# Will this change to a Trainium2 kernel pass its check?

The kernel runs 3 model parts in a row (jina, sd15, granite350) on the 8 cores of one Trainium2 chip. It is written with Tile and Bass and kept as a source tree under src/, which a build step joins into one file. The check builds it, runs it in the instruction-level simulator with the race detector on, and compares the outputs with a reference. The source before the change passes.

## The change

~~~diff
--- a/src/common/consts.py
+++ b/src/common/consts.py
@@ -1,6 +1,6 @@
 from types import SimpleNamespace
 import numpy as np
-from concourse import bass, mybir
+from concourse import mybir
 from src.common.arena import F32
 from src.common.section import Section
 ALU = mybir.AluOpType
@@ -8,40 +8,29 @@
     r = arena.consts
     c = SimpleNamespace()
     c.eye, c.ones = r.place("eye", [128, 128]), r.place("ones", [128, 128])
-    c.ramp = r.place("ramp", [128, 128], F32)
-    c.shift = r.place("shift", [128, 2], F32)
-    c.shift_row, c.own_row = r.place("shift_row", [1, 2], F32), r.place("own_row", [1, 5])
+    c.slope_row = r.place("slope_row", [1, 3])
     c.eps = {e: r.place(f"eps{e}", [128, 1], F32) for e in (1e-05, 1e-06)}
-    c.raw = [r.place(f"vec_raw{i}", [128, 128]) for i in range(2)]
-    c.vec = [r.place(f"vec{i}", [128, 128], F32) for i in range(2)]
+    c.raw = [r.place(f"vec_raw{i}", [128, 128]) for i in range(3)]
+    c.vec = [r.place(f"vec{i}", [128, n], F32) for i, n in enumerate((8, 128, 128))]
     return c
-def load_own(k):
-    c = k.const
-    shift = k.nc.inline_tensor(np.array([[0.0, 1.0], [-1.0, 0.0]], np.float32), name="parity_table")
-    k.stream.load("load_own", [
-        (c.shift_row, c.shift_row[:], shift[bass.ds(k.parity, 1), :]), (c.own_row, c.own_row[:, 0:3], k.ins["jina_slope"][:].unsqueeze(0)),
-    ])
-def spread_own(k, bank):
+def spread_slopes(k, bank):
     c, slope = k.const, k.jina.slope
-    with Section(k, "own", c.shift_row, c.own_row, c.ones, c.shift, slope, bank) as s:
-        d = s.dve(k.dve.tensor_copy(out=c.own_row[:, 3:5], in_=c.shift_row[:]))
-        k.pe.wait_ge(s.DVE, d)
-        n = s.pe(k.pe.matmul(bank[:, 0:5], lhsT=c.ones[0:1, :], rhs=c.own_row[:], start=True, stop=True))
+    with Section(k, "slopes", c.slope_row, c.ones, slope, bank) as s:
+        n = s.pe(k.pe.matmul(bank[:, 0:3], lhsT=c.ones[0:1, :], rhs=c.slope_row[:], start=True, stop=True))
         k.dve.wait_ge(s.PE, n)
         s.dve(k.dve.tensor_scalar(out=slope[:], in0=bank[:, 0:3], scalar1=-1.0, scalar2=None, op0=ALU.mult))
-        s.dve(k.dve.tensor_copy(out=c.shift[:], in_=bank[:, 3:5]))
 def make(k):
-    c = k.const
+    c, ramp = k.const, k.granite.shift
     with Section(k, "consts", *c.eps.values()) as s:
         d = s.dve(k.dve.memset(c.ones[:], 1.0))
         s.out(s.DVE, d, c.ones)
-        n = s.pool(k.pool.iota(c.ramp[:], [[1, 128]], base=0, channel_multiplier=-1, allow_small_or_imprecise_dtypes=True))
+        n = s.pool(k.pool.iota(ramp[:], [[1, 128]], base=0, channel_multiplier=-1, allow_small_or_imprecise_dtypes=True))
         for t in c.raw:
             d = s.dve(k.dve.memset(t[:], 0.0))
             s.out(s.DVE, d, t)
         k.dve.wait_ge(s.POOL, n)
-        d = s.dve(k.dve.tensor_scalar(out=c.eye[:], in0=c.ramp[:], scalar1=0.0, scalar2=None, op0=ALU.is_equal))
-        s.out(s.DVE, d, c.eye, c.ramp)
+        d = s.dve(k.dve.tensor_scalar(out=c.eye[:], in0=ramp[:], scalar1=0.0, scalar2=None, op0=ALU.is_equal))
+        s.out(s.DVE, d, c.eye, ramp)
         for e, t in c.eps.items():
             s.dve(k.dve.memset(t[:], e))
 
--- a/src/common/vectors.py
+++ b/src/common/vectors.py
@@ -1,9 +1,9 @@
 from src.common import mm
 from src.common.section import Section
 REPEATED = ("granite350_cos", "granite350_sin")
-def table(early, late):
+def table(*tiles):
     rows = {}
-    for tile, layer in enumerate((early, late)):
+    for tile, layer in enumerate(tiles):
         at = 0
         for name, widths in layer:
             rows[name] = (tile, at, widths)
@@ -27,9 +27,10 @@
 def make(k, tile, bank):
     c = k.const
     with Section(k, "vectors", c.raw[tile], c.eye, c.vec[tile], bank) as s:
-        n = s.pe(mm.turn(k, bank[:, 0:128], c.raw[tile][:], c.eye[:]))
+        cols = c.vec[tile].shape[1]
+        n = s.pe(mm.turn(k, bank[:, 0:cols], c.raw[tile][:], c.eye[:, 0:cols]))
         k.act.wait_ge(s.PE, n)
-        s.act(k.act.copy(out=c.vec[tile][:], in_=bank[:, 0:128]))
+        s.act(k.act.copy(out=c.vec[tile][:], in_=bank[:, 0:cols]))
 def tile_of(k, name):
     return k.const.vec[k.vec_rows[name][0]]
 def column(k, name, i=0, rows=128):
--- a/src/granite/keys.py
+++ b/src/granite/keys.py
@@ -30,7 +30,7 @@
 def rotation(k):
     t, c = k.granite, k.const
     cos, sin = (vectors.column(k, f"granite350_{x}") for x in ("cos", "sin"))
-    with Section(k, "g_rotation", t.rot, t.shift, t.q2, c.eye, c.vec[1]) as s:
+    with Section(k, "g_rotation", t.rot, t.shift, t.q2, c.eye, c.vec[2]) as s:
         d = s.dve(k.dve.tensor_scalar(out=t.shift[:], in0=t.shift[:], scalar1=sin, scalar2=None, op0=ALU.mult))
         k.dve.wait_ge(s.DVE, d)
         s.dve(k.dve.scalar_tensor_tensor(out=t.rot[:], in0=c.eye[:], scalar=cos, in1=t.shift[:], op0=ALU.mult, op1=ALU.add))
--- a/src/jina/attend.py
+++ b/src/jina/attend.py
@@ -4,17 +4,17 @@
 from src.common.section import Section
 ACT, ALU = mybir.ActivationFunctionType, mybir.AluOpType
 def gaps(k):
-    t, shift = k.jina, k.const.shift
-    with Section(k, "j_gaps", t.gap, shift) as s:
-        n = s.pool(k.pool.iota(t.gap[:], [[0, 2], [2, 640]], base=-512, channel_multiplier=-2, allow_small_or_imprecise_dtypes=True))
+    t = k.jina
+    with Section(k, "j_gaps", t.gap) as s:
+        n = s.pool(k.pool.iota(t.gap[:], [[1, 3], [2, 640]], base=-513, channel_multiplier=-2, allow_small_or_imprecise_dtypes=True))
         k.act.wait_ge(s.POOL, n)
-        for i in range(2):
-            s.act(k.act.activation(out=t.gap[:, i, :], in_=t.gap[:, i, :], func=ACT.Abs, bias=shift[:, i : i + 1]))
+        s.act(k.act.activation(out=t.gap[:], in_=t.gap[:], func=ACT.Abs))
 def biases(k):
     t = k.jina
+    gap = t.gap[:, bass.ds(1 - k.pool_parity, 2), :]
     with Section(k, "j_bias", t.gap, t.slope, *t.bias) as s:
         for c in range(3):
-            s.dve(k.dve.tensor_scalar(out=t.bias[c][:], in0=t.gap[:], scalar1=t.slope[:, c : c + 1], scalar2=None, op0=ALU.mult))
+            s.pool(k.pool.tensor_scalar(out=t.bias[c][:], in0=gap, scalar1=t.slope[:, c : c + 1], scalar2=None, op0=ALU.mult))
 def window(slot):
     return slice(256 - 128 * slot, 640 - 128 * slot)
 def units(p, first):
@@ -24,12 +24,11 @@
     ]
 def scores(k, u, bank):
     t = k.jina
-    rows = slice(64, 128) if u.c == 1 else slice(0, 64)
-    q, key = (t.q_c, t.k_c) if u.c == 2 else (t.q_ab, t.k_ab)
+    q, key = t.q[u.c], t.kq_c if u.c == 2 else t.k_ab
     cols = bass.ds(k.pe_parity * 384 + 128 * u.slot, 128) if u.c == 2 else slice(128 * u.slot, 128 * u.slot + 128)
     with Section(k, "j_scores", q, key, bank) as s:
         for lo, hi in ((0, 512), (512, 768)):
-            last = k.pe.matmul(bank[:, lo:hi], lhsT=q[rows, cols], rhs=key[rows, lo:hi], start=True, stop=True)
+            last = k.pe.matmul(bank[:, lo:hi], lhsT=q[:, cols], rhs=key[:, lo:hi], start=True, stop=True)
         s.pe(last)
 def weigh(k, u, bank):
     t, b = k.jina, u.b
@@ -62,18 +61,18 @@
         s.out(s.PE, n, t.p[b], diag)
 def mix(k, u):
     t, p, pt, half = k.jina, u.p, k.jina.pt[u.d], u.p.part.half
-    bank = k.ps.b6 if u.c == 2 else k.ps.b7
-    rows = slice(64, 128) if u.c == 1 else slice(0, 64)
-    out = bank[0:64, 384:512] if u.c == 2 else bank[rows, 0:128]
+    bank, at, first = ((k.ps.b7, 0, 0), (k.ps.b7, 128, 0), (k.ps.b6, 0, 128))[u.c]
     with Section(k, "j_mix", t.v, bank, *([k.const.vec[0], p.mix] if u.c else [])) as s:
-        n = s.pe(mm.acc(k, out, ((t.v[:, j, 64 * u.c : 64 * u.c + 64], pt[:, 128 * j : 128 * j + 128]) for j in range(6))))
+        v = lambda j: t.v[:, 192 * j + first : 192 * j + first + 128]
+        n = s.pe(mm.acc(k, bank[:, at : at + 128], ((v(j), pt[:, 128 * j : 128 * j + 128]) for j in range(6))))
         s.out(s.PE, n, pt)
         if u.c == 0:
             return
         blocks = 128 // half
         dst = p.mix[:, blocks * u.i : blocks * (u.i + 1), :]
-        split = lambda ap: ap.rearrange("p (s i) -> p s i", i=half)
         k.act.wait_ge(s.PE, n)
-        part, src, rows = (dst[:, :, 0:half], bank[:, 0:128], 128) if u.c == 1 else (dst[0:64, :, half : 2 * half], out, 64)
-        s.act(k.act.activation(out=part, in_=split(src), func=ACT.Identity, bias=vectors.column(k, "jina_b_v", u.c - 1, rows)))
+        low, high = slice(0, 64), slice(64, 128)
+        for rows, col, to, chunk in ((low, 0, 0, 0), (high, 128, 0, 0)) if u.c == 1 else ((low, 0, half, 1),):
+            src = bank[rows, col : col + 128].rearrange("p (s i) -> p s i", i=half)
+            s.act(k.act.activation(out=dst[rows, :, to : to + half], in_=src, func=ACT.Identity, bias=vectors.column(k, "jina_b_v", chunk)[rows]))
 
--- a/src/jina/config.py
+++ b/src/jina/config.py
@@ -9,8 +9,8 @@
     **{f"jina_b_{x}": (ALL,) for x in ("gate", "up")},
     "jina_w_down": (ALL, None),
 }
+HEAD_VECTORS = [(f"jina_b_{x}", (128, 64)) for x in "qkv"]
 VECTORS = [
-    *((f"jina_b_{x}", (128, 64)) for x in "qkv"),
     *((f"jina_{x}", (128,) * 6) for x in ("b_o", "g_a", "b_a", "b_down", "g_m", "b_m")),
     *((f"jina_b_{x}", (128,) * 3) for x in ("gate", "up")),
 ]
--- a/src/jina/load.py
+++ b/src/jina/load.py
@@ -6,6 +6,7 @@
 def keys(k):
     t, (_, _, wk), (_, _, wq) = k.jina, _weight(k, k.jina.wk, "k"), _weight(k, k.jina.wq, "q")
     k.stream.load("j_load_wk", [
+        (k.const.slope_row, k.const.slope_row[:], k.ins["jina_slope"][:].unsqueeze(0)),
         (t.wk, t.wk[:], wk[:, :, 0:128]), (t.wc, t.wc[:, :, 0:64], wk[:, :, 128:192]), (t.wc, t.wc[:, :, 64:128], wq[:, :, 128:192]),
     ], "act")
 def positions(k):
@@ -14,7 +15,7 @@
     k.stream.load("j_load_x", [(t.x[i], t.x[i][:], x[i // 3, i % 3]) for i in range(6)])
 def others(k):
     t, (_, _, wq) = k.jina, _weight(k, k.jina.wq, "q")
-    k.stream.load("j_load_wqv", [(t.wq, t.wq[:], wq[:, :, 0:128]), _weight(k, t.wv, "v")])
+    k.stream.load("j_load_wqv", [_weight(k, t.wv, "v"), (t.wq, t.wq[:], wq[:, :, 0:128])], "act")
 def own(k):
     t, ins = k.jina, k.ins
     loads, at = [], 0
--- a/src/jina/mixer.py
+++ b/src/jina/mixer.py
@@ -7,14 +7,20 @@
 def banks(k, p):
     return (k.ps.P1, k.ps.b6) if p.part.first == 0 else (k.ps.P0, k.ps.b5)
 def own_rows(k):
-    t, bank, eye = k.jina, k.ps.P1, k.const.eye
-    with Section(k, "j_own", t.xo, t.xo_t, bank, eye, k.const.vec[0]) as s:
-        for m in range(TILES):
-            last = mm.turn(k, bank[:, 128 * m : 128 * m + 96], t.xo[:, 128 * m : 128 * m + 128], eye[0:96, 0:96])
-        n = s.pe(last)
-        k.dve.wait_ge(s.PE, n)
-        view = bank[:, 0:768].rearrange("p (m r) -> p m r", m=TILES)[:, :, 0:96]
-        s.dve(k.dve.tensor_tensor(out=t.xo_t[:], in0=view, in1=vectors.columns(k, "jina_b_o", TILES, 96), op=ALU.add))
+    t, bank, eye = k.jina, k.ps.b6, k.const.eye
+    with Section(k, "j_own", t.xo, t.xo_t, bank, eye, k.const.vec[1]) as s:
+        for half in range(2):
+            if half:
+                k.pe.wait_ge(s.DVE, d)
+            for m in range(3):
+                at = 128 * (3 * half + m)
+                last = mm.turn(k, bank[:, 96 * m : 96 * m + 96], t.xo[:, at : at + 128], eye[0:96, 0:96])
+            n = s.pe(last)
+            k.dve.wait_ge(s.PE, n)
+            tiles = slice(3 * half, 3 * half + 3)
+            d = s.dve(k.dve.tensor_tensor(
+                out=t.xo_t[:, tiles], in0=bank[:, 0:288].rearrange("p (m r) -> p m r", m=3), in1=vectors.columns(k, "jina_b_o", TILES, 96)[:, tiles], op=ALU.add
+            ))
 def _added(k, s, p, n, base):
     rows = p.part.rows
     view = banks(k, p)[0][:, 0 : TILES * rows].rearrange("p (m r) -> p m r", m=TILES)
@@ -40,7 +46,7 @@
         gain=f"jina_g_{x}", bias=f"jina_b_{x}", eps=EPS, outs=outs,
     )
 def add_bias(k, p):
-    with Section(k, "j_bias_down", p.x1, k.const.vec[0]) as s:
+    with Section(k, "j_bias_down", p.x1, k.const.vec[1]) as s:
         s.dve(k.dve.tensor_tensor(out=p.x1[:], in0=p.x1[:], in1=vectors.columns(k, "jina_b_down", TILES, p.part.rows), op=ALU.add))
 def total(k, p):
     wide, _ = banks(k, p)
--- a/src/jina/plan.py
+++ b/src/jina/plan.py
@@ -12,6 +12,7 @@
     for p in (t.crit, t.rest):
         _rows(p, r)
         _feed(p, r)
+    t.gap = arena.region("jina_rows", t.crit.scratch).place("j_gap", [128, 3, 640], F32)
     t.xo = r.place("j_xo", [96, D])
     t.xo_t = r.place("j_xo_t", [128, TILES, 96], F32)
     t.y_s = r.place("s_y", [32, 640])
@@ -21,18 +22,13 @@
     t.x_t = r.place("j_x_t", [128, TILES, D])
     t.wk, t.wq, t.wc = (r.place(f"j_w{x}", [128, TILES, 128]) for x in "kqc")
     t.wv = r.place("j_wv", [128, TILES, 192])
-    at = r.used
-    t.gap = r.place("j_gap", [128, 2, 640], F32)
-    after, r.used = r.used, at
-    third = r.place("j_s2", [128, D], F32), r.place("j_p2", [128, D])
-    r.used = after
     t.slope = r.place("j_slope", [128, 3], F32)
     t.bias = [r.place(f"j_bias{c}", [128, 2, 640], F32) for c in range(3)]
-    t.k_ab, t.k_c = r.place("j_k_ab", [128, D]), r.place("j_k_c", [64, D])
-    t.q_ab, t.q_c = r.place("j_q_ab", [128, 384]), r.place("j_q_c", [64, D])
-    t.v = r.place("j_v", [128, 6, 192])
-    t.s = [*(r.place(f"j_s{i}", [128, D], F32) for i in range(2)), third[0]]
-    t.p = [*(r.place(f"j_p{i}", [128, D]) for i in range(2)), third[1]]
+    t.k_ab, t.kq_c = r.place("j_k_ab", [128, D]), r.place("j_kq_c", [128, D])
+    t.q = [r.place("j_q_a", [128, 384]), r.place("j_q_b", [128, 384]), r.place("j_q_c", [128, D])]
+    t.v = r.place("j_v", [128, 6 * 192 + 64])
+    t.s = [r.place(f"j_s{i}", [128, D], F32) for i in range(3)]
+    t.p = [r.place(f"j_p{i}", [128, D]) for i in range(3)]
     t.pt = [r.place(f"j_pt{i}", [128, D]) for i in range(2)]
     t.diag = [r.place(f"j_diag{i}", [128, 128]) for i in range(2)]
     t.low, t.sum, t.inv = ([r.place(f"j_{x}{i}", [128, 1], F32) for i in range(3)] for x in ("low", "sum", "inv"))
--- a/src/jina/qkv.py
+++ b/src/jina/qkv.py
@@ -2,62 +2,65 @@
 from src.common import mm, vectors
 from src.common.section import Section
 ACT, ALU = mybir.ActivationFunctionType, mybir.AluOpType
-def turn(k):
-    t = k.jina
-    with Section(k, "j_turn_x", *t.x, t.x_t, k.const.eye, k.ps.P0, k.ps.P1) as s:
-        _turn(k, s)
-def keys(k):
-    t = k.jina
-    with Section(k, "j_keys", t.x_t, t.wk, k.ps.P0) as s:
-        s.pe(_features(k, k.ps.P0, t.wk))
 def project(k):
+    t, ps, c = k.jina, k.ps, k.const
+    used = (*t.x, t.x_t, t.wk, t.wq, t.wc, t.wv, t.k_ab, t.kq_c, *t.q, t.v, c.eye, c.vec[0], ps.P0, ps.P1, ps.b4, ps.b5, ps.b6, ps.b7)
+    with Section(k, "j_qkv", *used) as s:
+        left = _turn(k, s, 0, None)
+        for i in range(6):
+            turned = left
+            if i < 5:
+                left = _turn(k, s, i + 1, turned)
+            else:
+                k.pe.wait_ge(s.ACT, turned[0])
+                k.pe.wait_ge(s.DVE, turned[1])
+            n = _block(k, s, i)
+            if i == 1 or i == 3:
+                k.act.wait_ge(s.PE, n)
+                s.act(k.act.copy(out=t.v[:, 192 * (i - 1) : 192 * (i + 1)], in_=(ps.b6 if i == 1 else ps.b7)[:, 0:384]))
+            if i == 3:
+                _leave(k, s, n, 0, 512)
+        mine = bass.ds(k.pe_parity * 384, 384)
+        q = s.pe(mm.acc(k, ps.b4[:, 0:384], ((t.wq[:, f, :], t.x_t[:, f, mine]) for f in range(6))))
+        _leave(k, s, n, 512, 768)
+        third = s.total[s.ACT]
+        s.act(k.act.copy(out=t.v[:, 960:1152], in_=ps.P1[:, 768:960]))
+        bias = lambda i, rows: vectors.column(k, "jina_b_q", i)[rows]
+        k.dve.wait_ge(s.PE, q)
+        for h, rows in enumerate((slice(0, 64), slice(64, 128))):
+            s.dve(k.dve.tensor_scalar(out=t.q[h][rows, :], in0=ps.b4[rows, 0:384], scalar1=bias(0, rows), scalar2=0.125, op0=ALU.add, op1=ALU.mult))
+        s.dve(k.dve.tensor_copy(out=t.v[:, 768:960], in_=ps.P0[:, 768:960]))
+        k.dve.wait_ge(s.ACT, third + 1)
+        s.dve(k.dve.tensor_scalar(out=t.q[2][0:64, :], in0=ps.P1[64:128, 0:768], scalar1=bias(1, slice(0, 64)), scalar2=0.125, op0=ALU.add, op1=ALU.mult))
+def _turn(k, s, i, left):
     t, ps = k.jina, k.ps
-    used = (t.x_t, t.wq, t.wc, t.k_ab, t.k_c, t.q_ab, t.q_c, k.const.vec[0], ps.P0, ps.P1, ps.b4)
-    with Section(k, "j_qkv", *used) as s:
-        _project(k, s)
-def _turn(k, s):
-    t, free = k.jina, []
-    for i in range(6):
-        bank = (k.ps.P0, k.ps.P1)[i % 2]
-        if i >= 2:
-            k.pe.wait_ge(*free[i - 2])
-        for f in range(6):
-            last = mm.turn(k, bank[:, 128 * f : 128 * f + 128], t.x[i][:, 128 * f : 128 * f + 128], k.const.eye[:])
+    if left:
+        k.pe.wait_ge(s.ACT, left[0])
+        k.pe.wait_ge(s.DVE, left[1])
+    at = slice(128 * i, 128 * i + 128)
+    for bank, first, count in ((ps.b4, 0, 4), (ps.b5, 4, 2)):
+        for f in range(count):
+            last = mm.turn(k, bank[:, 128 * f : 128 * f + 128], t.x[i][:, 128 * (first + f) : 128 * (first + f) + 128], k.const.eye[:])
         n = s.pe(last)
-        dst, src = t.x_t[:, :, 128 * i : 128 * i + 128], bank[:, 0:768].rearrange("p (f r) -> p f r", f=6)
-        if i % 2:
+        src = bank[:, 0 : 128 * count].rearrange("p (f r) -> p f r", f=count)
+        if first == 0:
             k.act.wait_ge(s.PE, n)
-            free.append((s.ACT, s.act(k.act.copy(out=dst, in_=src))))
+            a = s.act(k.act.copy(out=t.x_t[:, 0:4, at], in_=src))
         else:
             k.dve.wait_ge(s.PE, n)
-            free.append((s.DVE, s.dve(k.dve.tensor_copy(out=dst, in_=src))))
-def _features(k, ps, w):
-    t = k.jina
-    for a, b in ((0, 512), (512, 768)):
-        last = mm.acc(k, ps[:, a:b], ((w[:, f, :], t.x_t[:, f, a:b]) for f in range(6)))
-    return last
-def _project(k, s):
+            d = s.dve(k.dve.tensor_copy(out=t.x_t[:, 4:6, at], in_=src))
+    return a, d
+def _block(k, s, i):
     t, ps = k.jina, k.ps
-    col = lambda name, i, rows: vectors.column(k, name, i, rows)
-    s.dve(k.dve.tensor_scalar(out=t.k_ab[:], in0=ps.P0[:, 0:768], scalar1=col("jina_b_k", 0, 128), scalar2=None, op0=ALU.add))
-    mine = bass.ds(k.pe_parity * 384, 384)
-    n = s.pe(mm.acc(k, ps.b4[:, 0:384], ((t.wq[:, f, :], t.x_t[:, f, mine]) for f in range(6))))
+    at = slice(128 * i, 128 * i + 128)
+    for bank, w in ((ps.P0, t.wk), (ps.P1, t.wc)):
+        mm.acc(k, bank[:, at], ((w[:, f, :], t.x_t[:, f, at]) for f in range(6)))
+    bank, first = ((ps.b6, 0), (ps.b6, 192), (ps.b7, 0), (ps.b7, 192), (ps.P0, 768), (ps.P1, 768))[i]
+    return s.pe(mm.acc(k, bank[:, first : first + 192], ((t.x_t[:, f, at], t.wv[:, f, :]) for f in range(6))))
+def _leave(k, s, n, lo, hi):
+    t, ps = k.jina, k.ps
     k.dve.wait_ge(s.PE, n)
-    s.dve(k.dve.tensor_scalar(out=t.q_ab[:], in0=ps.b4[:, 0:384], scalar1=col("jina_b_q", 0, 128), scalar2=0.125, op0=ALU.add, op1=ALU.mult))
-    n = s.pe(_features(k, ps.P1, t.wc))
+    s.dve(k.dve.tensor_scalar(out=t.k_ab[:, lo:hi], in0=ps.P0[:, lo:hi], scalar1=vectors.column(k, "jina_b_k", 0), scalar2=None, op0=ALU.add))
     k.act.wait_ge(s.PE, n)
-    s.act(k.act.activation(out=t.k_c[:], in_=ps.P1[0:64, 0:768], func=ACT.Identity, bias=col("jina_b_k", 1, 64)))
-    k.dve.wait_ge(s.PE, n)
-    s.dve(k.dve.tensor_scalar(out=t.q_c[:], in0=ps.P1[64:128, 0:768], scalar1=col("jina_b_q", 1, 64), scalar2=0.125, op0=ALU.add, op1=ALU.mult))
-def values(k):
-    t, ps = k.jina, k.ps
-    banks = (ps.b6, ps.b7, ps.b5)
-    with Section(k, "j_values", t.x_t, t.wv, t.v, *banks) as s:
-        for i, bank in enumerate(banks):
-            for j in range(2):
-                block = slice(128 * (2 * i + j), 128 * (2 * i + j) + 128)
-                last = mm.acc(k, bank[:, 192 * j : 192 * j + 192], ((t.x_t[:, f, block], t.wv[:, f, :]) for f in range(6)))
-            n = s.pe(last)
-            k.act.wait_ge(s.PE, n)
-            s.act(k.act.copy(out=t.v[:, 2 * i : 2 * i + 2, :].rearrange("p a c -> p (a c)"), in_=bank[:, 0:384]))
+    s.act(k.act.activation(out=t.kq_c[:, lo:hi], in_=ps.P1[:, lo:hi], func=ACT.Identity, bias=vectors.column(k, "jina_b_k", 1)))
 
--- a/src/schedule.py
+++ b/src/schedule.py
@@ -28,7 +28,7 @@
     k.jina = j_plan.place(k.arena)
     k.sd15 = s_plan.place(k.arena, k.jina)
     k.granite = g_plan.place(k.arena, k.jina)
-    k.vec_rows = vectors.table(jina.VECTORS, sd15.VECTORS + granite.VECTORS)
+    k.vec_rows = vectors.table(jina.HEAD_VECTORS, jina.VECTORS, sd15.VECTORS + granite.VECTORS)
     with tc.manual_schedule():
         _begin(k)
         _jina(k)
@@ -41,36 +41,31 @@
 def _begin(k):
     name = lambda layer: [n for n, _ in layer]
     t, ps = k.jina, k.ps
+    k.pe_parity, k.pool_parity = (e.snap(e.partition_id() & 1) for e in (k.pe, k.pool))
     j_load.keys(k)
+    j_load.positions(k)
+    vectors.load(k, name(jina.HEAD_VECTORS), "act")
+    j_load.others(k)
     consts.make(k)
-    k.dve.memset(k.sd15.wcq[:, :, 640:688], 0.0)
-    k.dve.memset(t.wo_c[64:128], 0.0)
+    for view in (t.q[0][64:128], t.q[1][0:64], t.q[2][64:128], t.v[:, 1152:1216], t.wo_c[64:128], k.sd15.wcq[:, :, 640:688]):
+        k.dve.memset(view, 0.0)
     for p in (t.crit, t.rest):
         k.dve.memset(p.mix[:], 0.0)
-    k.pe_parity = k.pe.snap(k.pe.partition_id() & 1)
-    j_load.positions(k)
+    j_attend.gaps(k)
+    ffn.table(k, ffn.LOGS)
+    vectors.load(k, name(jina.VECTORS), "sp")
     k.pid = k.sp.partition_id()
-    k.parity = k.sp.snap(k.pid & 1)
-    consts.load_own(k)
-    j_load.others(k)
-    vectors.load(k, name(jina.VECTORS)[:3], "act")
-    ffn.table(k, ffn.LOGS)
-    warm(k, ps.b7, 4)
-    vectors.load(k, name(jina.VECTORS)[3:], "sp")
-    j_qkv.turn(k)
-    j_qkv.keys(k)
-    consts.spread_own(k, ps.b6)
-    j_attend.gaps(k)
-    vectors.make(k, 0, ps.b7)
     j_load.own(k)
     s_load.memory(k)
     s_load.own(k, None)
     vectors.load(k, name(sd15.VECTORS + granite.VECTORS), "sp")
     g_keys.shift_table(k)
     s_load.cross(k, None)
+    consts.spread_slopes(k, ps.b6)
+    vectors.make(k, 0, ps.b7)
+    j_attend.biases(k)
     j_qkv.project(k)
-    j_attend.biases(k)
-    j_mixer.own_rows(k)
+    vectors.make(k, 1, ps.b7)
 def _keys(k):
     next(k.keys)
 def _drip(k, n):
@@ -86,8 +81,8 @@
             j_attend.scores(k, u[n + 1], pair[(n + 1) % 2])
         if n < 9:
             j_attend.weigh(k, u[n], pair[n % 2])
-        if n == 0:
-            j_qkv.values(k)
+        if n == 1:
+            j_mixer.own_rows(k)
         if n == 7:
             g_load.past_keys(k, 0, token.drop(k))
         if 1 <= n < 10:
@@ -117,7 +112,7 @@
     exchange.scatter(k, crit.sums[:], crit.all[:])
     s_memory.make(k)
     exchange.gather(k, k.sd15.cross[:], k.sd15.pack[:], "side")
-    vectors.make(k, 1, ps.b4)
+    vectors.make(k, 2, ps.b4)
     j_mixer.total(k, crit)
     g_load.queries(k, 0, token.drop(k))
     _norm(k, j_mixer.job(k, crit, "m"), lambda: warm(k, ps.P1, 3, 512))
--- a/src/sd15/cross.py
+++ b/src/sd15/cross.py
@@ -21,7 +21,7 @@
     )
 def add_bias(k, name):
     t = k.sd15
-    with Section(k, "s_bias", t.x, k.const.vec[1]) as s:
+    with Section(k, "s_bias", t.x, k.const.vec[2]) as s:
         s.dve(k.dve.tensor_tensor(out=t.x[:], in0=t.x[:], in1=vectors.columns(k, name, TILES, ROWS), op=ALU.add))
 def total(k):
     t, bank = k.sd15, k.ps.P1
--- a/src/sd15/own.py
+++ b/src/sd15/own.py
@@ -13,7 +13,7 @@
     )
 def residual(k, y0):
     t = k.sd15
-    with Section(k, "s_residual", y0, t.x, k.const.vec[1]) as s:
+    with Section(k, "s_residual", y0, t.x, k.const.vec[2]) as s:
         s.dve(k.dve.tensor_tensor(out=t.x[:], in0=y0[:, 0:TILES, :], in1=vectors.columns(k, "sd15_b_o", TILES, ROWS), op=ALU.add))
 def _every(k):
     return k.sd15.all[:, :, 0 : TILES * ROWS].rearrange("p r (m i) -> p m r i", m=TILES)
~~~

## Review

The change moves Jina tiles, splits the bias vectors over three tiles and reorders engine work. In src/jina/plan.py the change moves j_gap into crit.scratch. Which tiles precede and follow each placement, and what is crit.scratch?

~~~text
$ cat -n src/jina/plan.py | sed -n '1,56p'
1	from types import SimpleNamespace
2	from src.common.arena import F32
3	from src.jina.config import CRIT, D, HIDDEN, REST, TILES
4	def place(arena):
5	    t = SimpleNamespace(crit=SimpleNamespace(part=CRIT), rest=SimpleNamespace(part=REST))
6	    _attention(t, arena.region("jina_attn"))
7	    w = arena.region("jina_weights")
8	    t.wo_ab, t.wo_c = (w.place(f"j_wo_{x}", [128, 4, D]) for x in ("ab", "c"))
9	    t.w_gate, t.w_up = (w.place(f"j_w_{x}", [128, TILES, HIDDEN]) for x in ("gate", "up"))
10	    t.w_down = w.place("j_w_down", [128, HIDDEN // 128, D])
11	    r = arena.region("jina_rows")
12	    for p in (t.crit, t.rest):
13	        _rows(p, r)
14	        _feed(p, r)
15	    t.xo = r.place("j_xo", [96, D])
16	    t.xo_t = r.place("j_xo_t", [128, TILES, 96], F32)
17	    t.y_s = r.place("s_y", [32, 640])
18	    return t
19	def _attention(t, r):
20	    t.x = [r.place(f"j_x{i}", [128, D]) for i in range(6)]
21	    t.x_t = r.place("j_x_t", [128, TILES, D])
22	    t.wk, t.wq, t.wc = (r.place(f"j_w{x}", [128, TILES, 128]) for x in "kqc")
23	    t.wv = r.place("j_wv", [128, TILES, 192])
24	    at = r.used
25	    t.gap = r.place("j_gap", [128, 2, 640], F32)
26	    after, r.used = r.used, at
27	    third = r.place("j_s2", [128, D], F32), r.place("j_p2", [128, D])
28	    r.used = after
29	    t.slope = r.place("j_slope", [128, 3], F32)
30	    t.bias = [r.place(f"j_bias{c}", [128, 2, 640], F32) for c in range(3)]
31	    t.k_ab, t.k_c = r.place("j_k_ab", [128, D]), r.place("j_k_c", [64, D])
32	    t.q_ab, t.q_c = r.place("j_q_ab", [128, 384]), r.place("j_q_c", [64, D])
33	    t.v = r.place("j_v", [128, 6, 192])
34	    t.s = [*(r.place(f"j_s{i}", [128, D], F32) for i in range(2)), third[0]]
35	    t.p = [*(r.place(f"j_p{i}", [128, D]) for i in range(2)), third[1]]
36	    t.pt = [r.place(f"j_pt{i}", [128, D]) for i in range(2)]
37	    t.diag = [r.place(f"j_diag{i}", [128, 128]) for i in range(2)]
38	    t.low, t.sum, t.inv = ([r.place(f"j_{x}{i}", [128, 1], F32) for i in range(3)] for x in ("low", "sum", "inv"))
39	def _rows(p, r):
40	    n, rows = p.part.name, p.part.rows
41	    p.mix = r.place(f"j_mix_{n}", [128, 8, rows])
42	    p.mix_in = r.place(f"j_mix_in_{n}", [128, 8, rows])
43	    p.x1 = r.place(f"j_x1_{n}", [128, TILES, rows], F32)
44	    p.x1_b = r.place(f"j_x1_b_{n}", [128, TILES, rows])
45	    p.all = r.place(f"j_all_{n}", [128, 8, TILES * rows])
46	    p.sums = r.place(f"j_sums_{n}", [128, 8, TILES * rows])
47	    p.y_t = r.place(f"j_y_t_{n}", [128, TILES, rows])
48	    p.y = r.place(f"j_y_{n}", [rows, D])
49	    p.z, p.c, p.w = (r.place(f"j_{x}_{n}", [128, TILES, rows], F32) for x in "zcw")
50	    p.z_b, p.q = (r.place(f"j_{x}_{n}", [128, TILES, rows]) for x in ("z_b", "q"))
51	    p.r = r.place(f"j_r_{n}", [128, 2, rows], F32)
52	def _feed(p, r):
53	    n, rows = p.part.name, p.part.count
54	    p.scratch = r.used
55	    p.big = [[r.place(f"j_f{i}{j}_{n}", [128, rows], F32) for i in range(3)] for j in range(2 if rows == 256 else 1)]
56	    p.hid = [r.place(f"j_hid{m}_{n}", [128, rows]) for m in range(3)]
~~~

src/schedule.py calls the steps of the kernel one after another. In what order do the steps of the changed begin phase run before the change?

~~~text
$ cat -n src/schedule.py | sed -n '1,80p'
1	from src.common import consts, exchange, ffn, norm, rows_out, token, vectors
2	from src.common.ctx import Ctx
3	from src.common.warm import warm
4	from src.granite import attend as g_attend
5	from src.granite import config as granite
6	from src.granite import feed as g_feed
7	from src.granite import keys as g_keys
8	from src.granite import load as g_load
9	from src.granite import plan as g_plan
10	from src.granite import project as g_project
11	from src.jina import attend as j_attend
12	from src.jina import config as jina
13	from src.jina import load as j_load
14	from src.jina import mixer as j_mixer
15	from src.jina import plan as j_plan
16	from src.jina import qkv as j_qkv
17	from src.sd15 import config as sd15
18	from src.sd15 import cross as s_cross
19	from src.sd15 import feed as s_feed
20	from src.sd15 import load as s_load
21	from src.sd15 import memory as s_memory
22	from src.sd15 import own as s_own
23	from src.sd15 import plan as s_plan
24	FLAT = "p m r -> p (m r)"
25	def run(tc, ins, outs):
26	    k = Ctx(tc, ins, outs)
27	    k.const = consts.place(k.arena)
28	    k.jina = j_plan.place(k.arena)
29	    k.sd15 = s_plan.place(k.arena, k.jina)
30	    k.granite = g_plan.place(k.arena, k.jina)
31	    k.vec_rows = vectors.table(jina.VECTORS, sd15.VECTORS + granite.VECTORS)
32	    with tc.manual_schedule():
33	        _begin(k)
34	        _jina(k)
35	        _sd15(k)
36	        _granite(k)
37	def _norm(k, job, gap):
38	    norm.center(k, job)
39	    gap()
40	    norm.finish(k, job)
41	def _begin(k):
42	    name = lambda layer: [n for n, _ in layer]
43	    t, ps = k.jina, k.ps
44	    j_load.keys(k)
45	    consts.make(k)
46	    k.dve.memset(k.sd15.wcq[:, :, 640:688], 0.0)
47	    k.dve.memset(t.wo_c[64:128], 0.0)
48	    for p in (t.crit, t.rest):
49	        k.dve.memset(p.mix[:], 0.0)
50	    k.pe_parity = k.pe.snap(k.pe.partition_id() & 1)
51	    j_load.positions(k)
52	    k.pid = k.sp.partition_id()
53	    k.parity = k.sp.snap(k.pid & 1)
54	    consts.load_own(k)
55	    j_load.others(k)
56	    vectors.load(k, name(jina.VECTORS)[:3], "act")
57	    ffn.table(k, ffn.LOGS)
58	    warm(k, ps.b7, 4)
59	    vectors.load(k, name(jina.VECTORS)[3:], "sp")
60	    j_qkv.turn(k)
61	    j_qkv.keys(k)
62	    consts.spread_own(k, ps.b6)
63	    j_attend.gaps(k)
64	    vectors.make(k, 0, ps.b7)
65	    j_load.own(k)
66	    s_load.memory(k)
67	    s_load.own(k, None)
68	    vectors.load(k, name(sd15.VECTORS + granite.VECTORS), "sp")
69	    g_keys.shift_table(k)
70	    s_load.cross(k, None)
71	    j_qkv.project(k)
72	    j_attend.biases(k)
73	    j_mixer.own_rows(k)
74	def _keys(k):
75	    next(k.keys)
76	def _drip(k, n):
77	    for _ in range(n):
78	        next(k.drip, None)
79	def _attention(k):
80	    crit, rest = k.jina.crit, k.jina.rest
~~~

The change places j_gap over crit.scratch, so a hazard: gap overrunning scratch into rest.mix. What are the sizes of CRIT and REST?

~~~text
$ cat -n src/jina/config.py | sed -n '1,22p'
1	HEADS4, ALL = ("core_a", "core_b"), ("core_a", "core_b", "hbm")
2	D, TILES, HIDDEN, HEAD = 768, 6, 384, 64
3	EPS = 1e-05
4	SHARDS = {
5	    **{f"jina_w_{x}": (None, HEADS4) for x in "qkv"},
6	    **{f"jina_b_{x}": (HEADS4,) for x in "qkv"},
7	    "jina_slope": (HEADS4,),
8	    **{f"jina_w_{x}": (None, ALL) for x in ("gate", "up")},
9	    **{f"jina_b_{x}": (ALL,) for x in ("gate", "up")},
10	    "jina_w_down": (ALL, None),
11	}
12	VECTORS = [
13	    *((f"jina_b_{x}", (128, 64)) for x in "qkv"),
14	    *((f"jina_{x}", (128,) * 6) for x in ("b_o", "g_a", "b_a", "b_down", "g_m", "b_m")),
15	    *((f"jina_b_{x}", (128,) * 3) for x in ("gate", "up")),
16	]
17	class Part:
18	    def __init__(self, name, first, count, slots):
19	        self.name, self.first, self.count, self.slots = name, first, count, slots
20	        self.rows, self.half = count // 8, count // 16
21	CRIT = Part("crit", 0, 256, (0,))
22	REST = Part("rest", 256, 512, (1, 2))
~~~

CRIT has count 256, so big is 2*3*256*4 = 6144 bytes and hid 3*256*2 = 1536, together 7680, equal to j_gap's 3*640*4 = 7680: no overrun into rest.mix. How do the vectors load and get read?

~~~text
$ cat -n src/common/vectors.py | sed -n '1,40p'
1	from src.common import mm
2	from src.common.section import Section
3	REPEATED = ("granite350_cos", "granite350_sin")
4	def table(early, late):
5	    rows = {}
6	    for tile, layer in enumerate((early, late)):
7	        at = 0
8	        for name, widths in layer:
9	            rows[name] = (tile, at, widths)
10	            at += len(widths)
11	        assert at <= 128, at
12	    return rows
13	def load(k, names, queue):
14	    loads = []
15	    for name in names:
16	        tile, at, widths = k.vec_rows[name]
17	        raw, src, done = k.const.raw[tile], k.ins[name], 0
18	        if name in REPEATED:
19	            loads.append((raw, raw[at : at + 1, :].rearrange("a (i w) -> a i w", w=32), src[:, :].unsqueeze(1).to_broadcast([1, 4, 32])))
20	        elif len(set(widths)) == 1:
21	            loads.append((raw, raw[at : at + len(widths), 0 : widths[0]], src[:].rearrange("(a w) -> a w", w=widths[0])))
22	        else:
23	            for i, w in enumerate(widths):
24	                loads.append((raw, raw[at + i : at + i + 1, 0:w], src[done : done + w].unsqueeze(0)))
25	                done += w
26	    k.stream.load("load_vectors", loads, queue)
27	def make(k, tile, bank):
28	    c = k.const
29	    with Section(k, "vectors", c.raw[tile], c.eye, c.vec[tile], bank) as s:
30	        n = s.pe(mm.turn(k, bank[:, 0:128], c.raw[tile][:], c.eye[:]))
31	        k.act.wait_ge(s.PE, n)
32	        s.act(k.act.copy(out=c.vec[tile][:], in_=bank[:, 0:128]))
33	def tile_of(k, name):
34	    return k.const.vec[k.vec_rows[name][0]]
35	def column(k, name, i=0, rows=128):
36	    tile, at, _ = k.vec_rows[name]
37	    return k.const.vec[tile][0:rows, at + i : at + i + 1]
38	def columns(k, name, count, n):
39	    tile, at, _ = k.vec_rows[name]
40	    return k.const.vec[tile][:, at : at + count].unsqueeze(2).to_broadcast([128, count, n])
~~~

vectors.load fills raw[0], yet the changed _begin puts that load ahead of consts.make, which memsets each raw tile to 0: a new hazard that the load is overwritten or races. How does Section order accesses, and what does out do?

~~~text
$ cat -n src/common/section.py | sed -n '1,27p'
1	class Section:
2	    def __init__(self, k, name, *used):
3	        self.used, self.ended, self.done, self.total = used, [], {}, {}
4	        self.PE, self.ACT, self.DVE, self.POOL = k.sems
5	        self._body = k.tc.tile_critical(name=name, done=self.done)
6	    def __enter__(self):
7	        self._body.__enter__()
8	        return self
9	    def __exit__(self, kind, *rest):
10	        if kind is None:
11	            for sem, n in self.total.items():
12	                self.done.setdefault((sem, n), []).extend(t[:] for t in self.used)
13	        return self._body.__exit__(kind, *rest)
14	    def out(self, sem, count, *tensors):
15	        self.done.setdefault((sem, count), []).extend(t[:] for t in tensors)
16	    def _count(self, sem, inst):
17	        inst.then_inc(sem, 1)
18	        self.total[sem] = self.total.get(sem, 0) + 1
19	        return self.total[sem]
20	    def pe(self, inst):
21	        return self._count(self.PE, inst)
22	    def act(self, inst):
23	        return self._count(self.ACT, inst)
24	    def dve(self, inst):
25	        return self._count(self.DVE, inst)
26	    def pool(self, inst):
27	        return self._count(self.POOL, inst)
~~~

Those Section lines set how waits and releases are formed. How does the stream issue loads, on which queue, and what orders a load against a DVE memset of the same tile in the same phase?

~~~text
$ cat -n src/common/stream.py | sed -n '1,30p'
1	def blocks(tensor, dst, src, width=256):
2	    n = dst.shape[-1]
3	    cut = lambda ap, a: ap[:, a : min(n, a + width)] if len(ap.shape) == 2 else ap[:, :, a : min(n, a + width)]
4	    return [(tensor, cut(dst, a), cut(src, a)) for a in range(0, n, width)]
5	class Stream:
6	    def __init__(self, k):
7	        self.k = k
8	        self.rings = {"sp": [k.tc.alloc_semaphore(f"load_sp{i}") for i in range(10)], "act": [k.tc.alloc_semaphore(f"load_act{i}") for i in range(6)]}
9	        self.turn = {"sp": 0, "act": 0}
10	    def load(self, name, loads, queue="sp", after=None):
11	        ring, done, total, own = self.rings[queue], {}, {}, {}
12	        engine = {"sp": self.k.sp, "act": self.k.act}[queue]
13	        if after is not None:
14	            engine.keepalive_nop([engine.lower_ap(after[:])])
15	        with self.k.tc.tile_critical(name=name, done=done):
16	            for tensor, dst, src in loads:
17	                if tensor.name not in own:
18	                    own[tensor.name] = ring[self.turn[queue] % len(ring)], tensor
19	                    self.turn[queue] += 1
20	                    sem = own[tensor.name][0]
21	                    if sem in total:
22	                        engine.wait_ge(sem, total[sem])
23	                sem = own[tensor.name][0]
24	                engine.dma_start(out=dst, in_=src).then_inc(sem, 16)
25	                total[sem] = total.get(sem, 0) + 16
26	            last = {}
27	            for sem, tensor in own.values():
28	                last.setdefault(sem, []).append(tensor)
29	            for sem, tensors in last.items():
30	                done[(sem, total[sem])] = [t[:] for t in tensors]
~~~

The stream lines show how a load is tied to tiles. consts.make memsets every c.raw tile and names it through s.out, so the open question is how Tile orders that memset against the earlier raw[0] load. Which docs lines describe tile_critical, done and manual_schedule?

~~~text
$ grep -rnE 'tile_critical|manual_schedule' docs
(library or docs, not printed)
~~~

The grep pointed to docs/trainium-docs/programming-models/02-tile.md, lines 118 to 194, for critical sections and manual order. What does a section wait for at its start, and which later uses does a done entry release?

~~~text
$ cat -n docs/trainium-docs/programming-models/02-tile.md | sed -n '114,192p'
(library or docs, not printed)
~~~

The Tile page (02-tile.md, line 153) has each instruction in a section with done= held back until what came before on the tensors it touches is finished, so the raw[0] memset likely follows the load and zeroes it. Back to j_gap: which tiles does sd15/plan.py place under it?

~~~text
$ cat -n src/sd15/plan.py | sed -n '1,33p'
1	from types import SimpleNamespace
2	from src.common.arena import F32
3	from src.sd15.config import D, HEADS, KEYS, MEM, ROWS, TILES, WIDTH
4	def place(arena, jina):
5	    t = SimpleNamespace(all=jina.crit.all, sums=jina.crit.sums, big=jina.crit.big, hid=jina.crit.hid, y=jina.y_s)
6	    w = arena.region("sd15_weights")
7	    t.wcq = w.place("s_wcq", [128, TILES, D + 48])
8	    t.wco = w.place("s_wco", [WIDTH, HEADS, D])
9	    t.wq, t.wk, t.wv = (w.place(f"s_w{x}", [128, TILES, WIDTH]) for x in "qkv")
10	    t.wo = w.place("s_wo", [WIDTH, D])
11	    t.w_gate, t.w_up = (w.place(f"s_w_{x}", [128, TILES, 320]) for x in ("gate", "up"))
12	    t.w_down = w.place("s_w_down", [128, 3, D])
13	    m = arena.region("jina_rows", jina.rest.scratch)
14	    t.mem, t.mem_t = m.place("s_mem", [128, 768]), m.place("s_mem_t", [128, 6, 128])
15	    t.wck, t.wcv = (m.place(f"s_wc{x}", [128, 6, WIDTH]) for x in "kv")
16	    t.pack = m.place("s_pack", [128, MEM + WIDTH])
17	    t.cross = arena.consts.place("s_cross", [128, 8, MEM + WIDTH])
18	    _rows(t, arena.region("sd15_rows"))
19	    _attention(t, arena.region("jina_rows", jina.crit.scratch))
20	    return t
21	def _attention(t, r):
22	    t.qk, t.v_t = r.place("s_qk", [WIDTH, 2 * KEYS]), r.place("s_v_t", [WIDTH, KEYS])
23	    t.v = r.place("s_v", [128, 2, WIDTH])
24	    t.p, t.pt = r.place("s_p", [128, 2, KEYS]), r.place("s_pt", [128, 2, KEYS])
25	    t.mix = r.place("s_mix", [WIDTH, KEYS])
26	def _rows(t, r):
27	    t.x = r.place("s_x", [128, TILES, ROWS], F32)
28	    t.c, t.w = (r.place(f"s_{x}", [128, TILES, ROWS], F32) for x in "cw")
29	    t.h, t.q, t.z_b, t.y_t = (r.place(f"s_{x}", [128, TILES, ROWS]) for x in ("h", "q", "z_b", "y_t"))
30	    t.r = r.place("s_r", [128, 2, ROWS], F32)
31	    t.diag = [r.place(f"s_diag{i}", [128, 128]) for i in range(2)]
32	    t.low, t.neg, t.sum, t.inv = (r.place(f"s_{x}", [128, 2], F32) for x in ("low", "neg", "sum", "inv"))
33	    t.cross_q, t.cross_mix = (r.place(f"s_cross_{x}", [WIDTH, HEADS * ROWS]) for x in ("q", "mix"))
~~~

The SD15 placement above shows what lies from crit.scratch. Which of these tiles do the early loads of the begin phase fill, and could one fall between the gap iota and the bias reads?

~~~text
$ cat -n src/sd15/load.py | sed -n '1,22p'
1	from src.common.stream import blocks
2	TILED = "(t p) c -> p t c"
3	def memory(k):
4	    t, ins = k.sd15, k.ins
5	    loads = [(t.mem, t.mem[:], ins["sd15_mem"][:, :])]
6	    loads += [(w, w[:], ins[f"sd15_w_{x}"][:, :].rearrange(TILED, p=128)) for w, x in ((t.wck, "ck"), (t.wcv, "cv"))]
7	    k.stream.load("s_load_memory", loads)
8	def _weight(k, w, x):
9	    return w, w[:], k.ins[f"sd15_w_{x}"][:, :].rearrange(TILED, p=128)
10	def own(k, after):
11	    t = k.sd15
12	    k.stream.load("s_load_own", [*(_weight(k, w, x) for w, x in ((t.wq, "q"), (t.wk, "k"), (t.wv, "v"))), (t.wo, t.wo[:], k.ins["sd15_w_o"][:, :])], after=after)
13	def cross(k, after):
14	    t, (_, _, cq) = k.sd15, _weight(k, k.sd15.wcq, "cq")
15	    co = k.ins["sd15_w_co"][:, :].rearrange("(h e) c -> e h c", h=8)
16	    k.stream.load("s_load_cross", blocks(t.wcq, t.wcq[:, :, 0:640], cq) + blocks(t.wco, t.wco[:], co), after=after)
17	def feed(k, after):
18	    t, down = k.sd15, k.ins["sd15_w_down"]
19	    loads = [*blocks(*_weight(k, t.w_gate, "gate")), *blocks(*_weight(k, t.w_up, "up"))]
20	    loads += blocks(t.w_down, t.w_down[:, 0:2, :], down[0:256, :].rearrange(TILED, p=128))
21	    loads += blocks(t.w_down, t.w_down[0:64, 2, :], down[256:320, :])
22	    k.stream.load("s_load_feed", loads, after=after)
~~~

The SD15 load lines above decide which tiles are filled early. Does reference.py use jina_b_q, jina_b_k and jina_b_v, and how are inputs drawn?

~~~text
$ cat -n reference.py | sed -n '1,80p'
1	"""3 layers in a row; each one after the first takes a block of the output before it, and every output is returned.
2	1. One jina-bert-v2 layer on 768 positions.
3	2. One SD-1.5 transformer block layer on 256 positions, attending to 128 source positions.
4	3. One Granite-4.0-350M layer, one new token for each of 128 sequences with a cache of 256.
5	"""
6	import jax
7	import jax.numpy as jnp
8	kernel_name = 'stack_jina_sd15_granite350'
9	
10	def _draw(key, shape, scale, shift):
11	    return (shift + scale * jax.random.normal(key, shape, jnp.float32)).astype(jnp.bfloat16)
12	
13	def _angles(first, count, width, base):
14	    steps = base ** (-jnp.arange(0, width, 2, dtype=jnp.float32) / width)
15	    return jnp.arange(first, first + count, dtype=jnp.float32)[:, None] * steps[None, :]
16	
17	def setup_inputs():
18	    ks = jax.random.split(jax.random.key(0), 58)
19	    return {'jina_x': _draw(ks[0], (768, 768), 1.0, 0.0), 'jina_w_q': _draw(ks[1], (768, 768), 0.04691, 0.0), 'jina_b_q': _draw(ks[2], (768,), 0.1, 0.0), 'jina_w_k': _draw(ks[3], (768, 768), 0.04691, 0.0), 'jina_b_k': _draw(ks[4], (768,), 0.1, 0.0), 'jina_w_v': _draw(ks[5], (768, 768), 0.036084, 0.0), 'jina_b_v': _draw(ks[6], (768,), 0.1, 0.0), 'jina_w_o': _draw(ks[7], (768, 768), 0.072169, 0.0), 'jina_b_o': _draw(ks[8], (768,), 0.1, 0.0), 'jina_g_a': _draw(ks[9], (768,), 0.1, 1.0), 'jina_b_a': _draw(ks[10], (768,), 0.1, 0.0), 'jina_w_gate': _draw(ks[11], (768, 3072), 0.036084, 0.0), 'jina_b_gate': _draw(ks[12], (3072,), 0.1, 0.0), 'jina_w_up': _draw(ks[13], (768, 3072), 0.036084, 0.0), 'jina_b_up': _draw(ks[14], (3072,), 0.1, 0.0), 'jina_w_down': _draw(ks[15], (3072, 768), 0.018042, 0.0), 'jina_b_down': _draw(ks[16], (768,), 0.1, 0.0), 'jina_g_m': _draw(ks[17], (768,), 0.1, 1.0), 'ji
20	
21	def _ln(v, gain, bias, eps):
22	    c = v - jnp.mean(v, axis=-1, keepdims=True)
23	    return c * jax.lax.rsqrt(jnp.mean(c * c, axis=-1, keepdims=True) + eps) * gain + bias
24	
25	def _rms(v, gain, eps):
26	    return v * jax.lax.rsqrt(jnp.mean(v * v, axis=-1, keepdims=True) + eps) * gain
27	
28	def _turn_granite350(v, cos, sin):
29	    n = cos.shape[-1]
30	    lo, hi, rest = (v[..., :n].copy(), v[..., n:2 * n].copy(), v[..., 2 * n:].copy())
31	    return jnp.concatenate([lo * cos - hi * sin, hi * cos + lo * sin, rest], axis=-1)
32	
33	def _jina(x, w_q, b_q, w_k, b_k, w_v, b_v, w_o, b_o, g_a, b_a, w_gate, b_gate, w_up, b_up, w_down, b_down, g_m, b_m, slope):
34	    x, w_q, b_q, w_k, b_k, w_v, b_v, w_o, b_o, g_a, b_a, w_gate, b_gate, w_up, b_up, w_down, b_down, g_m, b_m, slope = (a.astype(jnp.float32) for a in (x, w_q, b_q, w_k, b_k, w_v, b_v, w_o, b_o, g_a, b_a, w_gate, b_gate, w_up, b_up, w_down, b_down, g_m, b_m, slope))
35	    q = (x @ w_q + b_q).reshape(768, 12, 1, 64)
36	    k = (x @ w_k + b_k).reshape(768, 12, 64)
37	    val = (x @ w_v + b_v).reshape(768, 12, 64)
38	    s = jnp.einsum('tkge,rke->kgtr', q, k) * 0.125
39	    gap = jnp.arange(768)[:, None] - jnp.arange(768)[None, :]
40	    s = s - slope.reshape(12, 1, 1, 1) * jnp.abs(gap).astype(jnp.float32)
41	    mix = jnp.einsum('kgtr,rke->tkge', jax.nn.softmax(s, axis=-1), val).reshape(768, 768)
42	    y = mix @ w_o + b_o
43	    x = _ln(x + y, g_a, b_a, 1e-05)
44	    hid = jax.nn.gelu(x @ w_gate + b_gate, approximate=True) * (x @ w_up + b_up)
45	    y = hid @ w_down + b_down
46	    x = _ln(x + y, g_m, b_m, 1e-05)
47	    return x.astype(jnp.bfloat16)
48	
49	def _sd15(x, mem, g_a, b_a, w_q, w_k, w_v, w_o, b_o, g_c, b_c, w_cq, w_ck, w_cv, w_co, b_co, g_m, b_m, w_gate, b_gate, w_up, b_up, w_down, b_down):
50	    x, mem, g_a, b_a, w_q, w_k, w_v, w_o, b_o, g_c, b_c, w_cq, w_ck, w_cv, w_co, b_co, g_m, b_m, w_gate, b_gate, w_up, b_up, w_down, b_down = (a.astype(jnp.float32) for a in (x, mem, g_a, b_a, w_q, w_k, w_v, w_o, b_o, g_c, b_c, w_cq, w_ck, w_cv, w_co, b_co, g_m, b_m, w_gate, b_gate, w_up, b_up, w_down, b_down))
51	    h = _ln(x, g_a, b_a, 1e-05)
52	    q = (h @ w_q).reshape(256, 8, 1, 80)
53	    k = (h @ w_k).reshape(256, 8, 80)
54	    val = (h @ w_v).reshape(256, 8, 80)
55	    s = jnp.einsum('tkge,rke->kgtr', q, k) * 0.111803399
56	    mix = jnp.einsum('kgtr,rke->tkge', jax.nn.softmax(s, axis=-1), val).reshape(256, 640)
57	    y = mix @ w_o + b_o
58	    x = x + y
59	    h = _ln(x, g_c, b_c, 1e-05)
60	    q = (h @ w_cq).reshape(256, 8, 1, 80)
61	    k = (mem @ w_ck).reshape(128, 8, 80)
62	    val = (mem @ w_cv).reshape(128, 8, 80)
63	    s = jnp.einsum('tkge,rke->kgtr', q, k) * 0.111803399
64	    mix = jnp.einsum('kgtr,rke->tkge', jax.nn.softmax(s, axis=-1), val).reshape(256, 640)
65	    y = mix @ w_co + b_co
66	    x = x + y
67	    h = _ln(x, g_m, b_m, 1e-05)
68	    hid = jax.nn.gelu(h @ w_gate + b_gate, approximate=True) * (h @ w_up + b_up)
69	    y = hid @ w_down + b_down
70	    x = x + y
71	    return x.astype(jnp.bfloat16)
72	
73	def _granite350(x, g_a, w_q, w_k, w_v, k_past, v_past, w_o, g_m, w_gate, w_up, w_down, cos, sin):
74	    x, g_a, w_q, w_k, w_v, k_past, v_past, w_o, g_m, w_gate, w_up, w_down, cos, sin = (a.astype(jnp.float32) for a in (x, g_a, w_q, w_k, w_v, k_past, v_past, w_o, g_m, w_gate, w_up, w_down, cos, sin))
75	    h = _rms(x, g_a, 1e-06)
76	    q = (h @ w_q).reshape(128, 4, 4, 64)
77	    k = (h @ w_k).reshape(128, 4, 64)
78	    val = (h @ w_v).reshape(128, 4, 64)
79	    q = _turn_granite350(q, cos[:, None, None, :], sin[:, None, None, :])
80	    k = _turn_granite350(k, cos[:, None, :], sin[:, None, :])
~~~

reference.py line 19 draws jina_b_q, jina_b_k and jina_b_v with scale 0.1, so zeroed biases differ from it. Line 153 of 02-tile.md, on sections with done=, covers a memset that comes after a load of the same tile. Does the check report wrong values in the Jina output?

## Verdict

1. The change loads the Jina head biases, which go to raw[0] and vec[0], before consts.make. In the old src/schedule.py, consts.make stood at line 45 and that load at line 56, so the zeroing came first.
2. The changed consts.make still memsets each raw tile to 0. Both stand in sections with done=, where by the Tile page an instruction is held back until what came before on the tensors it touches is finished, so DVE waits for the load and then erases it. No race or cycle follows from that order.
3. vectors.make(0) then turns zeros into vec[0]. The q, k and v biases all become 0, whereas reference.py line 19 draws them with scale 0.1. The result is finite and wrong; the tolerance was not seen, but the missing v bias likely exceeds it.
4. j_gap takes 3*640*4 = 7680 bytes at crit.scratch; big and hid take 6144 + 1536 = 7680, so rest.mix is untouched. The SD15 loads read do not fill the attention tiles placed there.
5. The gap slice from 1 - parity gives offsets (0, 1) or (-1, 0), as the old table did. Whether the build accepts its bounds is open but weighs less.
6. In j_qkv, PE waits for both copies before it reuses b4 and b5, and the P0, P1, b6 and b7 readers wait on PE counts. The zeroed q halves and v tail keep padded products finite.
7. The erased biases weigh most.

Forecast: wrong values.

## The check

~~~text
tile_stack_jina_sd15_granite350.py: 36 modules, 1509 lines
Relative error of output 0 in the simulator: 1.841e-01
Relative error of output 1 in the simulator: 3.377e-01
Relative error of output 2 in the simulator: 3.423e-01
E   AssertionError: relative error 1.841180e-01 > 2e-2 in output 0
E   assert 0.18411800900312256 < 0.02
1 failed
~~~

## Finding the cause

The check reported wrong values: relative error 0.184 against a limit of 2e-2 in output 0, and the errors of outputs 1 and 2 follow. Where exactly do consts.make and the head vector load stand in the changed src/schedule.py?

~~~text
$ cat -n src/schedule.py | sed -n '41,70p'
41	def _begin(k):
42	    name = lambda layer: [n for n, _ in layer]
43	    t, ps = k.jina, k.ps
44	    k.pe_parity, k.pool_parity = (e.snap(e.partition_id() & 1) for e in (k.pe, k.pool))
45	    j_load.keys(k)
46	    j_load.positions(k)
47	    vectors.load(k, name(jina.HEAD_VECTORS), "act")
48	    j_load.others(k)
49	    consts.make(k)
50	    for view in (t.q[0][64:128], t.q[1][0:64], t.q[2][64:128], t.v[:, 1152:1216], t.wo_c[64:128], k.sd15.wcq[:, :, 640:688]):
51	        k.dve.memset(view, 0.0)
52	    for p in (t.crit, t.rest):
53	        k.dve.memset(p.mix[:], 0.0)
54	    j_attend.gaps(k)
55	    ffn.table(k, ffn.LOGS)
56	    vectors.load(k, name(jina.VECTORS), "sp")
57	    k.pid = k.sp.partition_id()
58	    j_load.own(k)
59	    s_load.memory(k)
60	    s_load.own(k, None)
61	    vectors.load(k, name(sd15.VECTORS + granite.VECTORS), "sp")
62	    g_keys.shift_table(k)
63	    s_load.cross(k, None)
64	    consts.spread_slopes(k, ps.b6)
65	    vectors.make(k, 0, ps.b7)
66	    j_attend.biases(k)
67	    j_qkv.project(k)
68	    vectors.make(k, 1, ps.b7)
69	def _keys(k):
70	    next(k.keys)
~~~

Lines 47 and 49 answer it: the head vector load stands before consts.make, which still memsets each c.raw tile, while the loads at lines 56 and 61 stand after it. Does placing consts.make ahead of line 47 bring the three outputs within 2e-2?

The message reports a relative error of 0.184 in output 0, the Jina output, against a limit of 2e-2; outputs 1 and 2 take a block of the output before them. The change put vectors.load of HEAD_VECTORS at line 47 of src/schedule.py, ahead of consts.make at line 49. consts.make memsets each tile of c.raw to 0, raw[0] included. Both stand in sections with done=, and the load is the earlier one: the load of the q, k and v biases lands first, the DVE memset waits for it and then erases it. vectors.make(k, 0, ps.b7) at line 65 turns those zeros into vec[0], so the attention runs without its biases, which reference.py line 19 draws with scale 0.1. In the old source consts.make stood before every vector load in _begin.

~~~diff
--- a/src/schedule.py
+++ b/src/schedule.py
@@ -44,9 +44,9 @@
     k.pe_parity, k.pool_parity = (e.snap(e.partition_id() & 1) for e in (k.pe, k.pool))
     j_load.keys(k)
     j_load.positions(k)
+    consts.make(k)
     vectors.load(k, name(jina.HEAD_VECTORS), "act")
     j_load.others(k)
-    consts.make(k)
     for view in (t.q[0][64:128], t.q[1][0:64], t.q[2][64:128], t.v[:, 1152:1216], t.wo_c[64:128], k.sd15.wcq[:, :, 640:688]):
         k.dve.memset(view, 0.0)
     for p in (t.crit, t.rest):
~~~

The check likely passes. The memset of raw[0] now precedes the load, so the load waits for DVE and the six bias rows survive into vec[0]. The error of output 0 should fall below 2e-2, and outputs 1 and 2 should follow, since nothing else found in the change alters values.

~~~text
tile_stack_jina_sd15_granite350.py: 36 modules, 1509 lines
Relative error of output 0 in the simulator: 3.979e-03
Relative error of output 1 in the simulator: 7.113e-03
Relative error of output 2 in the simulator: 7.384e-03
1 passed
~~~

The fix was run again with one part left out at a time (lines of the changed kernel):
- src/schedule.py:47: needed; without it: E   concourse.bass_interp.WorkerFailure: Worker process crashed during simulation: 1 (exit code 1), 2 (exit code 1), 3 (exit code 1), 4 (exit code 1), 5 (exit code 1), 6 (exit code 1), 7 (exit code 1)
- src/schedule.py:49: needed; without it: E   AssertionError: relative error 1.841180e-01 > 2e-2 in output 0

## Why

In src/schedule.py the change put the act-queue load of HEAD_VECTORS, which writes the Jina q, k and v biases into c.raw[0], before consts.make, whose DVE memset sets each c.raw tile to 0. The biases were thus erased before vectors.make built vec[0] from raw[0]. The check gave a relative error of 0.184 in output 0 against a limit of 2e-2. With consts.make moved ahead of the load it passed at 3.979e-03; with only the removal of the later call left out, the error was 0.184 again. The runs do not show how much each bias contributed.

In these runs, a clearing of raw[0] after its bias load failed, even with another clearing before the load, while clearing it only before the load held, as in the source before the change.

Read before the verdict: src/jina/plan.py:1-56, src/schedule.py:1-80, src/jina/config.py:1-22, src/common/vectors.py:1-40, src/common/section.py:1-27, src/common/stream.py:1-30, docs/trainium-docs/programming-models/02-tile.md:114-192, src/sd15/plan.py:1-33, src/sd15/load.py:1-22, reference.py:1-80.
